# Will this change to a Trainium2 kernel pass its check?

The kernel runs 3 model parts in a row (granite350, mixerl, yuan) on the 8 cores of one Trainium2 chip. It is written with Tile and Bass and kept as a source tree under src/, which a build step joins into one file. The check builds it, runs it in the instruction-level simulator with the race detector on, and compares the outputs with a reference. The source before the change passes.

## The change

~~~diff
--- a/src/common/arena.py
+++ b/src/common/arena.py
@@ -12,7 +12,7 @@
     "g_y": ((8, 128), BF), "m_y": ((3, 128), BF), "part": ((3, 1024), BF), "parts": ((3, 8, 128), BF),
 }
 GRANITE_FRONT = {
-    "g_x": ((8, 1024), BF), "g_wqkv": ((8, 256), BF), "g_cs": ((8, 2, 32), BF),     "g_rstd": ((8,), F32), "g_junk": ((8, 128), BF), "g_xt": ((2, 8, 128), BF), "g_ss": ((8,), F32), "g_ssg0": ((8, 3), F32), "g_ssg1": ((8, 5), F32), "g_csr": ((2, 32), F32), "g_t1": ((3, 2, 32), F32), "g_t2": ((3, 2, 32), F32),
+    "g_x": ((8, 1024), BF), "g_wqkv": ((8, 256), BF), "g_cs": ((8, 2, 32), BF),     "g_rstd": ((8,), F32), "g_junk": ((8, 128), BF), "g_xt": ((2, 8, 128), BF), "g_ss": ((8,), F32), "g_ssg": ((8, 8), F32), "g_csr": ((2, 32), F32), "g_t1": ((3, 2, 32), F32), "g_t2": ((3, 2, 32), F32),
     "g_qk": ((2, 192), BF), "g_q": ((8, 2, 128), BF), "g_k": ((1024,), BF), "g_v": ((8, 66), BF), "g_nmx": ((2, 2), F32),
     "g_nm": ((2,), BF), "g_p": ((8, 2, 128), BF), "g_rs": ((2,), F32), "g_mixn": ((128,), BF),
 }
--- a/src/common/stream.py
+++ b/src/common/stream.py
@@ -1,8 +1,8 @@
-RING = 8
-def issue(k, n, load):
+RING, DEPTH = 16, 3
+def issue(k, n, load, depth=RING):
     ready, dst, src = load
-    if n >= RING:
-        k.nc.sync.wait_ge(k.ring[n % RING], 16 * (n // RING))
+    if n >= depth:
+        k.nc.sync.wait_ge(k.ring[(n - depth) % RING], 16 * ((n - depth) // RING + 1))
     if ready:
         k.nc.sync.wait_ge(*ready)
     k.nc.sync.dma_start(out=dst, in_=src).then_inc(k.ring[n % RING], 16)
--- a/src/granite350/plan.py
+++ b/src/granite350/plan.py
@@ -7,10 +7,10 @@
     "granite350_w_gate": (None, ALL), "granite350_w_up": (None, ALL), "granite350_w_down": (ALL, None), "granite350_g_m": (ALL,),
 }
 FIRST = 0
-LOAD = {"xs": 1, "rows": 2, "wqkv": 3, "cs": 9, "wo": 15, "wgu": 18, "wd": 22}
-X = [0, 6, 8, 16, 17, 20, 21, 23]
-ROWS_OF_OTHERS = [7, 11, 12, 13, 14]
-STATS = [(0, 3), (3, 8)]
+LOAD = {"wqkv": 1, "rows": 4, "cs": 5, "xs": 7, "wo": 15, "wgu": 18, "wd": 22}
+X = [0, 8, 9, 16, 17, 20, 21, 23]
+ROWS_OF_OTHERS = range(10, 15)
+STATS = [(0, 1), (1, 3), (3, 8)]
 OUT = [(0, 3), (3, 8)]
 COUNT = 24
 def loads(k):
@@ -23,9 +23,9 @@
         src = k.ins[name].rearrange("(c p) -> c p", p=P)
         return m.rows[ROWS[to] : ROWS[to] + src.shape[0], :], src
     cs = [(m.g_cs[:, :, i], rows(n)) for i, n in enumerate(("cos", "sin"))]
-    out = [x[0], (m.g_xs[:], rows("x")[:, :, bass.ds(core * P, P)]), row("g_a", "granite350_g_a")]
-    out += [(m.g_wqkv[:, :, 0:128], rows("w_q")), (m.g_wqkv[:, :, 128:192], rows("w_k")), (m.g_wqkv[:, :, 192:256], rows("w_v"))]
-    out += [x[1], row("g_m", "granite350_g_m"), x[2], *cs, row("b_tu", "mixerl_b_tu0"), row("b_td", "mixerl_b_td0"), row("b_up", "mixerl_b_c0up"), row("y_g", "yuan_g_m")]
+    out = [x[0], (m.g_wqkv[:, :, 0:128], rows("w_q")), (m.g_wqkv[:, :, 128:192], rows("w_k")), (m.g_wqkv[:, :, 192:256], rows("w_v"))]
+    out += [row("g_a", "granite350_g_a"), *cs, (m.g_xs[:], rows("x")[:, :, bass.ds(core * P, P)]), x[1], x[2]]
+    out += [row("g_m", "granite350_g_m"), row("b_tu", "mixerl_b_tu0"), row("b_td", "mixerl_b_td0"), row("b_up", "mixerl_b_c0up"), row("y_g", "yuan_g_m")]
     out += [(m.g_wo[:], rows("w_o")), x[3], x[4], (m.g_wgu[:, :, 0:256], rows("w_gate")), (m.g_wgu[:, :, 256:512], rows("w_up"))]
     out += [x[5], x[6], (m.g_wd[:], rows("w_down")), x[7]]
     assert len(out) == COUNT
--- a/src/granite350/scales.py
+++ b/src/granite350/scales.py
@@ -2,22 +2,29 @@
 from src.common.isa import F
 from src.common.stream import RING
 from src.granite350.config import EPS
-from src.granite350.plan import LOAD, STATS
+from src.granite350.plan import LOAD, STATS, X as LOADS_X
 def squares(k, g, at, left):
     nc, m = k.nc, k.t
     pe, act, dve, pool = at
-    n, (a, b) = LOAD["xs"], STATS[g]
+    n, (a, b) = (LOADS_X[0] if g == 0 else LOAD["xs"]), STATS[g]
     nc.scalar.wait_ge(k.ring[n % RING], 16 * (n // RING + 1))
+    if g == 0:
+        nc.scalar.activation(out=m.g_junk[:].rearrange("p t n -> p (t n)"), in_=m.g_x[:, 0], func=F.Square, scale=2.0**-5, accum_out=m.g_ss[:, 0:1]).then_inc(k.act, 1)
+        left["squares"] = (k.act, act + 1)
+        return pe, act + 1, dve, pool
+    nc.scalar.wait_ge(*left["squares"])
     for t in range(a, b):
         nc.scalar.activation(out=m.g_junk[:, t], in_=m.g_xs[:, t], func=F.Square, scale=2.0**-5, accum_out=m.g_ss[:, t : t + 1]).then_inc(k.act, 1)
     nc.gpsimd.wait_ge(k.act, act + b - a)
-    to = (m.g_ssg0, m.g_ssg1)[g]
-    exchange.gather(k, to[:], m.g_ss[:, a:b], k.ss_in[g])
+    exchange.gather(k, m.g_ssg[:, :, a:b], m.g_ss[:, a:b], k.ss_in[g - 1])
     return pe, act + b - a, dve, pool
 def scales(k, g, at, left):
     m, (a, b) = k.t, STATS[g]
-    sums = (m.g_ssg0, m.g_ssg1)[g][:].rearrange("p r t -> p t r")
-    at = rms.scale(k, at, sums, m.g_rstd[:, a:b], EPS, (k.ss_in[g], exchange.PIECE))
+    if g == 0:
+        k.nc.vector.wait_ge(*left["squares"])
+        at = rms.inverse_root(k, at, m.g_ss[:, 0:1], m.g_rstd[:, 0:1], EPS)
+    else:
+        at = rms.scale(k, at, m.g_ssg[:, :, a:b].rearrange("p r t -> p t r"), m.g_rstd[:, a:b], EPS, (k.ss_in[g - 1], exchange.PIECE))
     for t in range(a, b):
         left["rstd", t] = (k.pool, at[3])
     return at
--- a/src/mixerl/channels.py
+++ b/src/mixerl/channels.py
@@ -29,9 +29,9 @@
 def up(k, j, at, left):
     nc, m = k.nc, k.t
     pe, act, dve, pool = at
-    n = LOAD["wup"]
     b = k.banks[HIDDEN[j]][:, 0 : TILES * P]
-    nc.tensor.wait_ge(k.ring[n % RING], 16 * (n // RING + 1))
+    for n in range(LOAD["wup"], LOAD["wup"] + 8 if j == 0 else LOAD["wup"]):
+        nc.tensor.wait_ge(k.ring[n % RING], 16 * (n // RING + 1))
     nc.tensor.wait_ge(k.h2_in, exchange.PIECE)
     nc.tensor.wait_ge(*left["bank", HIDDEN[j]])
     group.product(nc, b, [(m.m_wup[:, r, j * P : j * P + P], m.m_h2g[:, r]) for r in range(8)]).then_inc(k.pe, 1)
@@ -43,8 +43,8 @@
     nc, m = k.nc, k.t
     pe, act, dve, pool = at
     banks = (MIXED_UP, HIDDEN[0:2], HIDDEN[2:4])[i]
-    n = LOAD["wdn"]
-    nc.tensor.wait_ge(k.ring[n % RING], 16 * (n // RING + 1))
+    for n in range(LOAD["wdn"], LOAD["wdn"] + 8 if i == 0 else LOAD["wdn"]):
+        nc.tensor.wait_ge(k.ring[n % RING], 16 * (n // RING + 1))
     for half, b in enumerate(banks):
         nc.tensor.wait_ge(*left["bank", b])
         for j in range(4):
--- a/src/mixerl/plan.py
+++ b/src/mixerl/plan.py
@@ -4,14 +4,18 @@
 SPEC = {f"mixerl_{n}": (ALL,) for n in ("g_t0", "b_t0", "g_c0", "b_c0", "b_c0up", "b_c0down")}
 SPEC |= {"mixerl_w_c0up": (None, ALL), "mixerl_w_c0down": (ALL, None)}
 FIRST = before.FIRST + before.COUNT
-LOAD = {"vec": FIRST, "wtu": FIRST + 5, "wtd": FIRST + 6, "wup": FIRST + 7, "wdn": FIRST + 8}
-COUNT = 9
+LOAD = {"vec": FIRST, "wtu": FIRST + 5, "wtd": FIRST + 8, "wup": FIRST + 10, "wdn": FIRST + 18}
+COUNT = 26
 def loads(k):
     m = k.t
     g = {n[len("mixerl_") :]: v for n, v in k.ins.items() if n.startswith("mixerl_")}
     rows = lambda name: g[name].rearrange("(c p) n -> p c n", p=P)
     out = [(m.m_row[0:1, i], g[n].rearrange("(o n) -> o n", o=1)) for i, n in enumerate(("g_t0", "b_t0", "g_c0", "b_c0", "b_c0down"))]
-    out += [(m.m_wtu[:], rows("w_tu0")), (m.m_wtd[:], rows("w_td0")), (m.m_wup[:], rows("w_c0up")), (m.m_wdn[:], rows("w_c0down"))]
+    for to, name, at_once in ((m.m_wtu, "w_tu0", 1), (m.m_wtd, "w_td0", 2), (m.m_wup, "w_c0up", 1)):
+        blocks = to.shape[1]
+        out += [(to[:, c : c + at_once], rows(name)[:, c : c + at_once]) for c in range(0, blocks, at_once)]
+    for c in range(4):
+        out += [(m.m_wdn[:, c, a : a + 512], rows("w_c0down")[:, c, a : a + 512]) for a in (0, 512)]
     assert len(out) == COUNT
     return out
 
--- a/src/mixerl/tokens.py
+++ b/src/mixerl/tokens.py
@@ -7,8 +7,8 @@
 def up(k, at, left):
     nc, m = k.nc, k.t
     pe, act, dve, pool = at
-    n = LOAD["wtu"]
-    nc.tensor.wait_ge(k.ring[n % RING], 16 * (n // RING + 1))
+    for n in range(LOAD["wtu"], LOAD["wtu"] + 3):
+        nc.tensor.wait_ge(k.ring[n % RING], 16 * (n // RING + 1))
     for i in range(TILES):
         nc.tensor.wait_ge(*left["h", 0, i])
         for j, b in enumerate(HIDDEN):
@@ -26,9 +26,9 @@
 def down(k, i, at, left):
     nc, m = k.nc, k.t
     pe, act, dve, pool = at
-    n = LOAD["wtd"]
     bank = MIXED_UP[i % 2]
-    nc.tensor.wait_ge(k.ring[n % RING], 16 * (n // RING + 1))
+    for n in (LOAD["wtd"], LOAD["wtd"] + 1):
+        nc.tensor.wait_ge(k.ring[n % RING], 16 * (n // RING + 1))
     nc.tensor.wait_ge(*left["u"])
     nc.tensor.wait_ge(*left["bank", bank])
     b = k.banks[bank][:, 0:P]
--- a/src/order.py
+++ b/src/order.py
@@ -1,6 +1,6 @@
 ORDER = [
-    ("consts",), ("turn", 0), ("prepare",), ("squares", 0), ("scales", 0), ("turn", 1), ("project", 0), ("others",), ("squares", 1), ("project", 1),
-    ("split", 0), ("peak", 0, 0), ("split", 1), ("turn", 2), ("scales", 1), ("row", 0), ("turn", 3), ("peak", 1, 0), ("project", 2), ("weights", 0),
+    ("consts",), ("turn", 0), ("prepare",), ("squares", 0), ("squares", 1), ("scales", 0), ("scales", 1), ("turn", 1), ("project", 0), ("others",), ("squares", 2), ("project", 1),
+    ("split", 0), ("peak", 0, 0), ("split", 1), ("turn", 2), ("scales", 2), ("row", 0), ("turn", 3), ("peak", 1, 0), ("project", 2), ("weights", 0),
     ("norm", 0), ("row", 1), ("split", 2), ("project", 3), ("mix", 0), ("peak", 2, 0), ("send", 0), ("weights", 1), ("norm", 1), ("split", 3),
     ("peak", 2, 1), ("turn", 4), ("mix", 1), ("turn", 5), ("send", 1), ("row", 2), ("resid", 0), ("project", 4), ("rturn", 0), ("peak", 3, 0),
     ("weights", 2), ("norm", 2), ("peak", 3, 1), ("resid", 1), ("project", 5), ("row", 3), ("rturn", 1), ("mix", 2), ("split", 4), ("gate", 0),
--- a/src/schedule.py
+++ b/src/schedule.py
@@ -12,16 +12,13 @@
     "mhand": mixer_finish.hand_over, "msend": mixer_finish.send,
     "fold": fold.fold, "yscale": gate.scales, "ygate": gate.gate, "yhid": gate.hidden, "yturn": gate.turn, "ydn": down.down, "yadd": down.add,
 }
-GAP = 3
 def run(k):
+    for n, load in enumerate(granite_plan.loads(k)):
+        stream.issue(k, n, (None, *load))
+    for n, load in enumerate([(None, *load) for load in mixer_plan.loads(k)] + yuan_plan.loads(k), mixer_plan.FIRST):
+        stream.issue(k, n, load, stream.DEPTH)
     left = {("bank", b): (k.pe, 0) for b in range(8)}
     at = (0, 0, 0, 0)
-    for n, load in enumerate(granite_plan.loads(k), granite_plan.FIRST):
-        stream.issue(k, n, (None, *load))
-    later = [(None, *load) for load in mixer_plan.loads(k)] + yuan_plan.loads(k)
-    for i, (what, *args) in enumerate(order.ORDER):
+    for what, *args in order.ORDER:
         at = STEPS[what](k, *args, at, left)
-        if i % GAP == 0 and i // GAP < len(later):
-            k.nc.sync.wait_ge(k.pe, at[0])
-            stream.issue(k, mixer_plan.FIRST + i // GAP, later[i // GAP])
 
--- a/src/yuan/down.py
+++ b/src/yuan/down.py
@@ -7,7 +7,7 @@
     nc, m = k.nc, k.t
     pe, act, dve, pool = at
     banks = (4 * i + 1, 4 * i + 2) if h == 0 else (4 * i + 3, 4 * i)
-    for n in range(LOAD["wd"], LOAD["wd"] + 6):
+    for n in range(LOAD["wd"], LOAD["wd"] + 24 if (i, h) == (0, 0) else LOAD["wd"]):
         nc.tensor.wait_ge(k.ring[n % RING], 16 * (n // RING + 1))
     nc.tensor.wait_ge(*left["y turned", i])
     for q, b in enumerate(banks):
--- a/src/yuan/plan.py
+++ b/src/yuan/plan.py
@@ -5,7 +5,7 @@
 SPEC = {"yuan_w_gate": (None, ALL), "yuan_w_up": (None, ALL), "yuan_w_down": (ALL, None)}
 FIRST = before.FIRST + before.COUNT
 LOAD = {"w": FIRST, "wd": FIRST + 32}
-COUNT = 38
+COUNT = 56
 def loads(k):
     m = k.t
     out = []
@@ -14,7 +14,8 @@
             for i, n in enumerate(("yuan_w_gate", "yuan_w_up")):
                 ready = (k.fold, 2 * c - 3 + i) if half and c > 1 else None
                 out.append((ready, to[:, i * HIDDEN : i * HIDDEN + HIDDEN], k.ins[n][row : row + P]))
-    out += [(None, m.y_wd[0:n, j], k.ins["yuan_w_down"][a : a + n]) for j, (a, n) in enumerate(BLOCKS)]
+    for j, (a, n) in enumerate(BLOCKS):
+        out += [(None, m.y_wd[0:n, j, b : b + 512], k.ins["yuan_w_down"][a : a + n, b : b + 512]) for b in range(0, 2048, 512)]
     assert len(out) == COUNT
     return out
 
~~~

## Review

The diff changes RING from 8 to 16, splits loads over more queue entries and alters the waits on k.ring. Where in src/ is k.ring allocated, with how many semaphores, and which lines wait on it or import RING or LOAD?

~~~text
$ grep -rnE 'RING|\.ring|LOAD\b|ROWS_OF_OTHERS|LOADS_X|g_ssg|g_ss\b|ss_in' src
src/common/kit.py:3:from src.common.stream import RING
src/common/kit.py:8:    k.ring = [nc.alloc_semaphore(f"load{i}") for i in range(RING)]
src/common/kit.py:15:    k.ss_in = [nc.alloc_semaphore(f"ss_in{g}") for g in range(2)]
src/common/arena.py:15:    "g_x": ((8, 1024), BF), "g_wqkv": ((8, 256), BF), "g_cs": ((8, 2, 32), BF),     "g_rstd": ((8,), F32), "g_junk": ((8, 128), BF), "g_xt": ((2, 8, 128), BF), "g_ss": ((8,), F32), "g_ssg0": ((8, 3), F32), "g_ssg1": ((8, 5), F32), "g_csr": ((2, 32), F32), "g_t1": ((3, 2, 32), F32), "g_t2": ((3, 2
src/common/stream.py:1:RING = 8
src/common/stream.py:4:    if n >= RING:
src/common/stream.py:5:        k.nc.sync.wait_ge(k.ring[n % RING], 16 * (n // RING))
src/common/stream.py:8:    k.nc.sync.dma_start(out=dst, in_=src).then_inc(k.ring[n % RING], 16)
src/granite350/output.py:4:from src.common.stream import RING
src/granite350/output.py:6:from src.granite350.plan import LOAD
src/granite350/output.py:18:    n = LOAD["wo"]
src/granite350/output.py:19:    nc.tensor.wait_ge(k.ring[n % RING], 16 * (n // RING + 1))
src/granite350/output.py:23:    n = LOAD["xs"]
src/granite350/output.py:24:    nc.vector.wait_ge(k.ring[n % RING], 16 * (n // RING + 1))
src/granite350/front.py:4:from src.common.stream import RING
src/granite350/front.py:5:from src.granite350.plan import LOAD, X as LOADS_X
src/granite350/front.py:9:    bank, n = FRONT[t % 2], LOADS_X[t]
src/granite350/front.py:12:    nc.tensor.wait_ge(k.ring[n % RING], 16 * (n // RING + 1))
src/granite350/front.py:35:        for n in (LOAD["cs"], LOAD["cs"] + 1):
src/granite350/front.py:36:            nc.vector.wait_ge(k.ring[n % RING], 16 * (n // RING + 1))
src/granite350/plan.py:10:LOAD = {"xs": 1, "rows": 2, "wqkv": 3, "cs": 9, "wo": 15, "wgu": 18, "wd": 22}
src/granite350/plan.py:12:ROWS_OF_OTHERS = [7, 11, 12, 13, 14]
src/granite350/ffn.py:4:from src.common.stream import RING
src/granite350/ffn.py:6:from src.granite350.plan import LOAD
src/granite350/ffn.py:15:    for n in (LOAD["wgu"], LOAD["wgu"] + 1):
src/granite350/ffn.py:16:        nc.tensor.wait_ge(k.ring[n % RING], 16 * (n // RING + 1))
src/granite350/ffn.py:40:    n = LOAD["wd"]
src/granite350/ffn.py:41:    nc.tensor.wait_ge(k.ring[n % RING], 16 * (n // RING + 1))
src/granite350/prepare.py:4:from src.common.stream import RING
src/granite350/prepare.py:5:from src.granite350.plan import LOAD, ROWS_OF_OTHERS
src/granite350/prepare.py:9:    n = LOAD["rows"]
src/granite350/prepare.py:10:    nc.tensor.wait_ge(k.ring[n % RING], 16 * (n // RING + 1))
src/granite350/prepare.py:13:    for n in range(LOAD["wqkv"], LOAD["wqkv"] + 3):
src/granite350/prepare.py:14:        nc.vector.wait_ge(k.ring[n % RING], 16 * (n // RING + 1))
src/granite350/prepare.py:22:    for n in ROWS_OF_OTHERS:
src/granite350/prepare.py:23:        nc.tensor.wait_ge(k.ring[n % RING], 16 * (n // RING + 1))
src/granite350/scales.py:3:from src.common.stream import RING
src/granite350/scales.py:5:from src.granite350.plan import LOAD, STATS
src/granite350/scales.py:9:    n, (a, b) = LOAD["xs"], STATS[g]
src/granite350/scales.py:10:    nc.scalar.wait_ge(k.ring[n % RING], 16 * (n // RING + 1))
(72 lines in all)
~~~

The grep showed k.ring sized from RING at kit.py line 8 and two ss_in semaphores at line 15; prepare.py waits at lines 10, 14 and 23 by LOAD and ROWS_OF_OTHERS, whose numbers the diff rewrites. Hazards so far: a wait that names the wrong load, a ring count that two loads can reach. From the ROWS_OF_OTHERS result: what does prepare.py read after those waits?

~~~text
$ cat -n src/granite350/prepare.py | sed -n '1,50p'
1	from src.common import columns
2	from src.common.arena import PEAKS
3	from src.common.isa import A
4	from src.common.stream import RING
5	from src.granite350.plan import LOAD, ROWS_OF_OTHERS
6	def fold(k, at, left):
7	    nc, m = k.nc, k.t
8	    nc.tensor.wait_ge(*left["ident"])
9	    n = LOAD["rows"]
10	    nc.tensor.wait_ge(k.ring[n % RING], 16 * (n // RING + 1))
11	    pe, act, dve, pool = columns.turn(k, 0, k.banks[PEAKS], at)
12	    left["bank", PEAKS] = (k.dve, dve)
13	    for n in range(LOAD["wqkv"], LOAD["wqkv"] + 3):
14	        nc.vector.wait_ge(k.ring[n % RING], 16 * (n // RING + 1))
15	    nc.vector.wait_ge(k.dve, dve)
16	    for c in range(8):
17	        nc.vector.tensor_scalar(out=m.g_wqkv[:, c], in0=m.g_wqkv[:, c], scalar1=columns.col(k, "g_a", c), scalar2=None, op0=A.mult).then_inc(k.dve, 1)
18	    left["w_qkv"] = (k.dve, dve + 8)
19	    return pe, act, dve + 8, pool
20	def others(k, at, left):
21	    nc = k.nc
22	    for n in ROWS_OF_OTHERS:
23	        nc.tensor.wait_ge(k.ring[n % RING], 16 * (n // RING + 1))
24	    nc.tensor.wait_ge(*left["bank", PEAKS])
25	    at = columns.turn(k, 1, k.banks[PEAKS], at)
26	    left["columns"] = left["bank", PEAKS] = (k.dve, at[2])
27	    return at
~~~

The new RING of 16 adds 8 semaphores. Which semaphores does kit.py allocate, and what else depends on RING there?

~~~text
$ cat -n src/common/kit.py | sed -n '1,60p'
1	from types import SimpleNamespace
2	from src.common import arena
3	from src.common.stream import RING
4	def open_kit(tc, ins):
5	    nc = tc.nc
6	    k = SimpleNamespace(tc=tc, nc=nc, ins=ins, t=arena.open_slab(nc), banks=arena.open_banks(nc))
7	    k.pe, k.act, k.dve, k.pool = (nc.alloc_semaphore(n) for n in ("pe", "act", "dve", "pool"))
8	    k.ring = [nc.alloc_semaphore(f"load{i}") for i in range(RING)]
9	    k.sent, k.told, k.posted = (nc.alloc_semaphore(n) for n in ("sent", "told", "posted"))
10	    for name in ("mix", "x1", "parts"):
11	        setattr(k, name + "_in", [nc.alloc_semaphore(f"{name}_in{s}") for s in range(3)])
12	        setattr(k, name + "_ok", [nc.alloc_semaphore(f"{name}_ok{s}") for s in range(3)])
13	    k.stat_in = [nc.alloc_semaphore(f"stat_in{n}") for n in range(2)]
14	    k.y0_in, k.y2_in = ([nc.alloc_semaphore(f"{n}{i}") for i in range(2)] for n in ("y0_in", "y2_in"))
15	    k.ss_in = [nc.alloc_semaphore(f"ss_in{g}") for g in range(2)]
16	    k.y1_in, k.h2_in, k.yt_in = (nc.alloc_semaphore(n) for n in ("y1_in", "h2_in", "yt_in"))
17	    k.fold, k.end = nc.alloc_semaphore("fold"), nc.alloc_semaphore("end")
18	    k.stored = {n: nc.alloc_semaphore(n) for n in ("g_yall0", "g_yall1", "m_yall", "y_yall0", "y_yall1")}
19	    return k
~~~

prepare.py lines 20-23 wait for loads 10 to 14 under the new numbers, and kit.py lines 7-18 allocate one ring semaphore per RING entry beside the others. schedule.py loses its wait on k.pe. Following the tile tables in the arena.py hunk: where are the m_ and y_ weights placed, and over which tiles?

~~~text
$ cat -n src/common/arena.py | sed -n '1,80p'
1	from types import SimpleNamespace
2	from src.common.isa import BANK, BF, F32, P
3	CONSTS = {
4	    "ident": ((128,), BF), "mask": ((128,), BF), "mask_t": ((2, 128), BF), "ones": ((128,), F32), "neg": ((128,), F32),
5	    "onesb": ((128,), BF), "negb": ((128,), BF), "half": ((8,), F32), "rows": ((128,), BF), "cols": ((60,), F32),
6	}
7	GRANITE_W = {"g_wo": ((8, 128), BF), "g_wgu": ((8, 512), BF), "g_wd": ((2, 1024), BF)}
8	MIXER_W = {"m_wtu": ((3, 512), BF), "m_wtd": ((4, 384), BF), "m_wup": ((8, 512), BF), "m_wdn": ((4, 1024), BF), "m_row": ((5, 128), BF), "m_vec": ((5, 128), BF)}
9	YUAN_W = {"y_w": ((8, 1376), BF), "y_wd": ((6, 2048), BF), "y_stage": ((2, 1376), BF), "y_fold": ((2, 688), F32)}
10	KEPT = {
11	    "m_bs": ((2, 3, 6), F32), "m_bg": ((2, 3, 8, 6), F32), "g_yall0": ((8, 384), BF), "g_yall1": ((8, 640), BF),
12	    "g_y": ((8, 128), BF), "m_y": ((3, 128), BF), "part": ((3, 1024), BF), "parts": ((3, 8, 128), BF),
13	}
14	GRANITE_FRONT = {
15	    "g_x": ((8, 1024), BF), "g_wqkv": ((8, 256), BF), "g_cs": ((8, 2, 32), BF),     "g_rstd": ((8,), F32), "g_junk": ((8, 128), BF), "g_xt": ((2, 8, 128), BF), "g_ss": ((8,), F32), "g_ssg0": ((8, 3), F32), "g_ssg1": ((8, 5), F32), "g_csr": ((2, 32), F32), "g_t1": ((3, 2, 32), F32), "g_t2": ((3, 2, 32), F32),
16	    "g_qk": ((2, 192), BF), "g_q": ((8, 2, 128), BF), "g_k": ((1024,), BF), "g_v": ((8, 66), BF), "g_nmx": ((2, 2), F32),
17	    "g_nm": ((2,), BF), "g_p": ((8, 2, 128), BF), "g_rs": ((2,), F32), "g_mixn": ((128,), BF),
18	}
19	GRANITE_FFN = {
20	    "g_xs": ((8, 128), BF), "g_mix": ((8, 128), BF), "g_mixg": ((3, 8, 128), BF), "g_x1n": ((8, 128), F32), "g_x1b": ((2, 128), BF),
21	    "g_junk1": ((8, 128), BF), "g_x1": ((8, 65), F32), "g_x1g": ((3, 8, 65), F32), "g_hr": ((8,), F32), "g_cc": ((8,), F32),
22	    "g_th": ((256,), F32), "g_tmp": ((256,), F32), "g_hid": ((256,), BF), "g_hidt": ((2, 128), BF),
23	}
24	MIXER = {
25	    "m_mv": ((3, 2), F32), "m_rs": ((3,), F32), "m_h": ((3, 128), F32), "m_hb": ((3, 128), BF),
26	    "m_u": ((4, 128), BF), "m_x2": ((3, 128), F32), "m_h2t": ((384,), BF), "m_h2g": ((8, 384), BF), "m_hid": ((4, 384), BF),
27	    "m_yall": ((3, 8, 128), BF), "m_junk": ((2, 128), BF), "y_t": ((130,), F32), "y_g": ((8, 130), F32),
28	}
29	YUAN = {
30	    "y_hr": ((2,), F32), "y_cc": ((2,), F32), "y_th": ((2, 688), F32), "y_tmp": ((2, 688), F32), "y_hid": ((2, 688), BF),
31	    "y_hidt": ((2, 6, 128), BF), "y_y": ((2, 2, 128), BF), "y_yall0": ((2, 8, 128), BF), "y_yall1": ((2, 8, 128), BF),
32	}
33	LAYOUT = [
34	    ("consts", CONSTS, None), ("granite_w", GRANITE_W, None), ("mixer_w", MIXER_W, None), ("yuan_w", YUAN_W, None), ("kept", KEPT, None),
35	    ("front", GRANITE_FRONT, None), ("ffn", GRANITE_FFN, None), ("mixer", MIXER, "front"), ("yuan", YUAN, "ffn"),
36	]
37	SIZE = {BF: 2, F32: 4}
38	FRONT, PEAKS, WEIGHTS, MIXED, GATE = (0, 1), 2, (3, 4), 5, (6, 7)
39	HIDDEN, MIXED_UP = (0, 1, 2, 3), (4, 5)
40	def bytes_of(shape, dtype):
41	    n = SIZE[dtype]
42	    for d in shape:
43	        n *= d
44	    return (n + 31) // 32 * 32
45	def offsets():
46	    base, end, out = {}, 0, {}
47	    for region, tensors, on in LAYOUT:
48	        at = base[region] = end if on is None else base[on]
49	        for name, (shape, dtype) in tensors.items():
50	            out[name] = at
51	            at += bytes_of(shape, dtype)
52	        end = max(end, at)
53	    return out, end
54	def slab_of(nc):
55	    return nc.sbuf_tensor("slab", [P, offsets()[1] // 4], F32)
56	def open_slab(nc):
57	    table, size = offsets()
58	    start = nc.sbuf_base - size
59	    assert start % 32 == 0
60	    return SimpleNamespace(
61	        **{name: nc.alloc_sbuf_tensor_at(name, [P, *shape], dtype, offset=start + table[name])
62	           for _, tensors, _ in LAYOUT for name, (shape, dtype) in tensors.items()})
63	def open_banks(nc):
64	    return [nc.alloc_psum_tensor(f"bank{i}", [P, BANK], F32) for i in range(8)]
~~~

arena.py lines 33-36 put mixer_w and yuan_w in regions of their own; g_ssg takes 256 bytes, as 96 plus 160 did. The stream.py hunk opens a further hazard: load 24 waits for load 21, yet increments ring[8] like load 8. What do the docs say about completion order on a DMA queue and about shared semaphores?

~~~text
$ grep -rnE '[Ff][Ii][Ff][Oo]|in order|out of order|same queue|semaphore race|complet(e|ion|es) (in|out)' docs
(library or docs, not printed)
~~~

The grep answers with 05-dma-engines.md lines 131, 425 and 427, among others; line 427 names the full count of a DMA's completion semaphore as what shows that its data has landed. Loads 24 to 36 share ring entries with loads 8 to 20, where no sync wait for the latter is visible in the stream.py hunk. Where does lib/concourse say how its detector orders such increments?

~~~text
$ grep -rnE 'semaphore race|[Ss]em(aphore)?.{0,40}race|race.{0,50}sem(aphore)?|[Ff][Ii][Ff][Oo].{0,60}(queue|DMA|dma)|same.{0,10}queue' lib/concourse
(library or docs, not printed)
~~~

The lib grep pointed to bass_interp.py line 2868, a replay by the detector before the increment, and integration.py line 438, a rejection about signals; neither line says how DMA increments on one queue are ordered. Which lines of bass_interp.py and of the stubs describe the detector's rules for waits and increments?

~~~text
$ grep -rnE '[Rr]ace.?[Dd]etect|vector clock|happens.before|concurrent.{0,30}(inc|signal|update)' lib/concourse
(library or docs, not printed)
~~~

The grep pointed to race_detector.pyi, lines 2, 75 and 112-241; bass_interp.py gave no rule in the printed lines, so the rule for increments is still not shown. Does the class in that stub state how increments of one DMA queue are ordered, or what makes a wait ambiguous?

~~~text
$ cat -n lib/concourse/race_detector.pyi | sed -n '108,187p'
(library or docs, not printed)
~~~

The stub, lines 125-143, has a method by which a DMA's completion also proves the accesses of packets at or below a given position on each listed ring: their reads, and under a flag their writes. Ambiguous waits it does not define. Which callers set that flag, and does a plain sync-engine load get it?

~~~text
$ grep -rnE 'proves_earlier_writes|prove_dma_ring_prefix|\bSOW\b|strict.?order' lib/concourse
(library or docs, not printed)
~~~

The grep found no caller in the Python files of lib/concourse; the two names stand in the stub, so which loads get the write proof is not shown there. The earlier docs result pointed to 05-dma-engines.md lines 425-427. Do the lines around them give the full ordering rule?

~~~text
$ cat -n docs/trainium-docs/engines/05-dma-engines.md | sed -n '408,450p'
(library or docs, not printed)
~~~

Lines 423-427 of 05-dma-engines.md say that, for two descriptors in the same queue of the same SDMA engine, completion of the later one guarantees the read of the earlier but not its write, and that the issuing engine should await the earlier DMA's completion semaphore ahead of issuing one that depends on it. The diff also leaves open whether the sync engine has another duty behind yuan's k.fold waits, and whether gather and inverse_root fit. Which src/ lines use nc.sync or k.fold, or define gather or inverse_root?

~~~text
$ grep -rnE 'nc\.sync|k\.fold|def (gather|inverse_root|scale|turn|issue)|PIECE =|stream\.' src
src/main.py:22:            nc.sync.dma_start(out=outs[0].rearrange("(t p) (r d) -> p r t d", p=128, r=8)[:, :, a:b], in_=tiles[:].rearrange("p r (t d) -> p r t d", d=128))
src/main.py:23:        nc.sync.dma_start(out=outs[1].rearrange("(t p) d -> p t d", p=128), in_=m.m_yall[:].rearrange("p t r d -> p t (r d)"))
src/main.py:25:            nc.sync.dma_start(out=outs[2][i * 128 : i * 128 + 128], in_=tiles[:].rearrange("p h r d -> p (h r d)"))
src/schedule.py:20:        stream.issue(k, n, (None, *load))
src/schedule.py:25:            k.nc.sync.wait_ge(k.pe, at[0])
src/schedule.py:26:            stream.issue(k, mixer_plan.FIRST + i // GAP, later[i // GAP])
src/common/kit.py:17:    k.fold, k.end = nc.alloc_semaphore("fold"), nc.alloc_semaphore("end")
src/common/stream.py:2:def issue(k, n, load):
src/common/stream.py:5:        k.nc.sync.wait_ge(k.ring[n % RING], 16 * (n // RING))
src/common/stream.py:7:        k.nc.sync.wait_ge(*ready)
src/common/stream.py:8:    k.nc.sync.dma_start(out=dst, in_=src).then_inc(k.ring[n % RING], 16)
src/common/rms.py:2:def inverse_root(k, at, x, out, eps):
src/common/rms.py:9:def scale(k, at, sums, out, eps, landed):
src/common/columns.py:5:def turn(k, g, bank, at):
src/common/exchange.py:2:def gather(k, out, mine, landed, pattern="R p f -> S p R f", **sizes):
src/common/pe.py:5:def turn(nc, out, blocks, ident):
src/granite350/output.py:35:def turn(k, t, at, left):
src/granite350/front.py:6:def turn(k, t, at, left):
src/granite350/plan.py:20:    core = k.nc.sync.partition_id()
src/granite350/ffn.py:26:def turn(k, t, at, left):
src/granite350/scales.py:17:def scales(k, g, at, left):
src/mixerl/norm.py:29:def scale(k, n, at, left):
src/yuan/gate.py:5:def scales(k, i, at, left):
src/yuan/gate.py:15:    nc.tensor.wait_ge(k.fold, 16)
src/yuan/gate.py:29:def turn(k, i, at, left):
src/yuan/plan.py:15:                ready = (k.fold, 2 * c - 3 + i) if half and c > 1 else None
src/yuan/fold.py:15:            nc.scalar.wait_ge(k.fold, 2 * c - 1 + i)
src/yuan/fold.py:20:        nc.vector.scalar_tensor_tensor(out=m.y_w[:, c, cols], in0=m.y_stage[:, c % 2, cols], scalar=columns.col(k, "y_g", 8 + c), in1=m.y_fold[:, i], op0=A.mult, op1=A.add).then_inc(k.fold, 1)
~~~

The grep placed nc.sync in stream.py, schedule.py, plan.py line 20 and main.py lines 22-25; inverse_root exists in rms.py. It did not show argument fit, sizes of gather or the fold order, which stay open. front.py lines 9-12, from the first grep, wait by LOADS_X. What does the waiter of load 8 on ring[8] read, and does any wait there tie it to load 24?

~~~text
$ cat -n src/granite350/front.py | sed -n '1,45p'
1	from src.common import pe as group
2	from src.common.arena import FRONT
3	from src.common.isa import A, BF, P
4	from src.common.stream import RING
5	from src.granite350.plan import LOAD, X as LOADS_X
6	def turn(k, t, at, left):
7	    nc, m = k.nc, k.t
8	    pe, act, dve, pool = at
9	    bank, n = FRONT[t % 2], LOADS_X[t]
10	    b, to = k.banks[bank][:].bitcast(BF), m.g_xt[:, t % 2].rearrange("p c n -> p (c n)")
11	    nc.tensor.wait_ge(*left["ident"])
12	    nc.tensor.wait_ge(k.ring[n % RING], 16 * (n // RING + 1))
13	    nc.tensor.wait_ge(*left["bank", bank])
14	    group.turn(nc, b, [m.g_x[:, t, c * P : c * P + P] for c in range(8)], m.ident).then_inc(k.pe, 1)
15	    if t % 2 == 0:
16	        nc.vector.wait_ge(k.pe, pe + 1)
17	        nc.vector.tensor_copy(to, b).then_inc(k.dve, 1)
18	        left["x turned", t] = left["bank", bank] = (k.dve, dve + 1)
19	        return pe + 1, act, dve + 1, pool
20	    nc.scalar.wait_ge(k.pe, pe + 1)
21	    nc.scalar.copy(to, b).then_inc(k.act, 1)
22	    left["x turned", t] = left["bank", bank] = (k.act, act + 1)
23	    return pe + 1, act + 1, dve, pool
24	def project(k, t, at, left):
25	    nc, m = k.nc, k.t
26	    pe, act, dve, pool = at
27	    bank = FRONT[t % 2]
28	    qkv = k.banks[bank][:, 0:256]
29	    rstd = m.g_rstd[:, t : t + 1]
30	    nc.tensor.wait_ge(*left["x turned", t])
31	    nc.tensor.wait_ge(*left["w_qkv"])
32	    group.product(nc, qkv, [(m.g_xt[:, t % 2, c], m.g_wqkv[:, c]) for c in range(8)]).then_inc(k.pe, 1)
33	    nc.vector.wait_ge(*left["rstd", t])
34	    if t == 0:
35	        for n in (LOAD["cs"], LOAD["cs"] + 1):
36	            nc.vector.wait_ge(k.ring[n % RING], 16 * (n // RING + 1))
37	    nc.vector.tensor_scalar(out=m.g_csr[:], in0=m.g_cs[:, t], scalar1=rstd, scalar2=None, op0=A.mult).then_inc(k.dve, 1)
38	    nc.vector.wait_ge(k.pe, pe + 1)
39	    nc.vector.tensor_scalar(out=m.g_v[:, t, 0:64], in0=qkv[:, 192:256], scalar1=rstd, scalar2=None, op0=A.mult).then_inc(k.dve, 1)
40	    z = qkv[:, 0:192].rearrange("p (h s n) -> p h s n", h=3, s=2)
41	    cos = m.g_csr[:, 0:1].unsqueeze(1).broadcast_to([P, 3, 2, 32])
42	    sin = m.g_csr[:, 1:2].broadcast_to([P, 3, 32])
43	    nc.vector.wait_ge(k.dve, dve + 1)
44	    nc.vector.tensor_tensor(out=m.g_t1[:], in0=z, in1=cos, op=A.mult).then_inc(k.dve, 1)
45	    nc.vector.tensor_tensor(out=m.g_t2[:, :, 0], in0=z[:, :, 1], in1=sin, op=A.mult).then_inc(k.dve, 1)
~~~

front.py lines 12-14 wait for 16 on ring[8] before reading x tile 1 (load 8), and nothing there ties this to load 24. Does the check report the reuse of the ring entries?

## Verdict

1. The change makes RING 16, renumbers the loads, splits weights, and issues all loads up front, with depth 16 for granite and 3 later.
2. Before, load n waited for load n-8 on the same semaphore (stream.py lines 4-5), so increments of one entry never overlapped.
3. Now load 24 waits for load 21 on ring[5], but increments ring[8], as load 8 does. Loads 16 to 23 waited for loads 0 to 7, so at load 24 the sync engine has not waited for load 8. The same holds for loads 25 to 36 against 9 to 20; the removed k.pe wait in schedule.py gave further order.
4. The reader is front.py lines 12-14: TensorE waits for 16 on ring[8], then reads g_x tile 1. prepare.py lines 22-23 wait likewise on ring[10] to ring[14] for loads 10 to 14, which loads 26 to 30 can reach.
5. Queue order is not taken to close this: 05-dma-engines.md line 427 says that placing a DMA and one dependent on it on the same queue does not replace the wait on the first one's semaphore. The stub has a write proof under a flag; whether plain loads get it was not shown.
6. Memory: arena.py lines 33-36 give mixer and yuan weights their own regions; g_ssg takes 256 bytes, as 96 plus 160 did. Renumbered X, cs and ROWS_OF_OTHERS match the new list.
7. Open, weighed lower: the inverse_root arguments, the strided gather, and whether sync waits on k.fold can block. The semaphore race is likely reported first.

Forecast: semaphore race.

## The check

~~~text
tile_stack_granite350_mixerl_yuan.py: 36 modules, 1043 lines
E   concourse.bass_interp.WorkerRaceCondition: Worker process crashed during simulation: 1 (exit code 1), 2 (exit code 1), 3 (exit code 1), 4 (exit code 1), 5 (exit code 1), 6 (exit code 1), 7 (exit code 1), 8 (exit code 1)
E   Worker 1 raised bass_rust.SemaphoreRace: SP (I-222) increments semaphore 115:load10 from 16 to 32 and is not ordered after PE (I-498)'s wait for it >= 16, which can be met by SP (I-195) (incremented it to 16) and also by this update: on hardware the wait may pass after either.
E   (The other workers' errors are in this exception's `raised`, and on stderr.)
1 failed
~~~

## Finding the cause

The check named load10: load 26 raises it to 32, unordered against the PE wait for 16, which load 10 also meets. Whether a sync wait for load 26's predecessor also leaves the k.fold waits free to pass was open. From the grep's fold.py lines 15 and 20: which loads does each fold wait for, and in what order?

~~~text
$ cat -n src/yuan/fold.py | sed -n '1,30p'
1	from src.common import columns
2	from src.common.isa import A, F
3	from src.common.stream import RING
4	from src.yuan.config import HIDDEN
5	from src.yuan.plan import LOAD
6	def fold(k, c, at, left):
7	    nc, m = k.nc, k.t
8	    pe, act, dve, pool = at
9	    nc.scalar.wait_ge(*left["columns"])
10	    nc.vector.wait_ge(*left["columns"])
11	    for i in range(2):
12	        cols, n = slice(i * HIDDEN, i * HIDDEN + HIDDEN), LOAD["w"] + 4 * c + i
13	        nc.scalar.wait_ge(k.ring[n % RING], 16 * (n // RING + 1))
14	        if c > 0:
15	            nc.scalar.wait_ge(k.fold, 2 * c - 1 + i)
16	        nc.scalar.activation(out=m.y_fold[:, i], in_=m.y_w[:, c, cols], func=F.Copy, scale=columns.col(k, "y_g", c)).then_inc(k.act, 1)
17	        n += 2
18	        nc.vector.wait_ge(k.ring[n % RING], 16 * (n // RING + 1))
19	        nc.vector.wait_ge(k.act, act + 1 + i)
20	        nc.vector.scalar_tensor_tensor(out=m.y_w[:, c, cols], in0=m.y_stage[:, c % 2, cols], scalar=columns.col(k, "y_g", 8 + c), in1=m.y_fold[:, i], op0=A.mult, op1=A.add).then_inc(k.fold, 1)
21	    return pe, act + 2, dve, pool
~~~

The stub lines 133-139 describe a proof that covers the packets at or below a given position on each listed ring. Whether the new depth test in the changed source also skips a wait that the former one made for small row loads is the open point. What does issue in the changed stream.py wait for now, line by line?

~~~text
$ cat -n src/common/stream.py | sed -n '1,12p'
1	RING, DEPTH = 16, 3
2	def issue(k, n, load, depth=RING):
3	    ready, dst, src = load
4	    if n >= depth:
5	        k.nc.sync.wait_ge(k.ring[(n - depth) % RING], 16 * ((n - depth) // RING + 1))
6	    if ready:
7	        k.nc.sync.wait_ge(*ready)
8	    k.nc.sync.dma_start(out=dst, in_=src).then_inc(k.ring[n % RING], 16)
~~~

The loads of yuan come after those of mixerl in the changed schedule.py, and the fold waits gate some of them. Their indexes against k.fold decide whether a wait in issue can block. From the plan.py hunk: what is the order of the yuan loads and which are gated?

~~~text
$ cat -n src/yuan/plan.py | sed -n '1,22p'
1	from src.common.isa import P
2	from src.mixerl import plan as before
3	from src.yuan.config import BLOCKS, HIDDEN
4	ALL = ("core_a", "core_b", "hbm")
5	SPEC = {"yuan_w_gate": (None, ALL), "yuan_w_up": (None, ALL), "yuan_w_down": (ALL, None)}
6	FIRST = before.FIRST + before.COUNT
7	LOAD = {"w": FIRST, "wd": FIRST + 32}
8	COUNT = 56
9	def loads(k):
10	    m = k.t
11	    out = []
12	    for c in range(8):
13	        for half, to, row in ((0, m.y_w[:, c], c * P), (1, m.y_stage[:, c % 2], 1024 + c * P)):
14	            for i, n in enumerate(("yuan_w_gate", "yuan_w_up")):
15	                ready = (k.fold, 2 * c - 3 + i) if half and c > 1 else None
16	                out.append((ready, to[:, i * HIDDEN : i * HIDDEN + HIDDEN], k.ins[n][row : row + P]))
17	    for j, (a, n) in enumerate(BLOCKS):
18	        out += [(None, m.y_wd[0:n, j, b : b + 512], k.ins["yuan_w_down"][a : a + n, b : b + 512]) for b in range(0, 2048, 512)]
19	    assert len(out) == COUNT
20	    return out
~~~

fold.py lines 14-20 and plan.py line 15 agree: for c above 1, the y_stage load i of block c waits for fold i of block c-2, count 2c-3+i; the y_w loads have no k.fold wait. Changed stream.py lines 4-5 wait for load n-depth and for no other load; with depth 3 that is not the load that last used the entry. Does the check pass once issue also awaits the former user of the same ring entry?

The message names load10: the load that takes it from 16 to 32 is unordered against a PE wait for 16. That load is number 26, since 26 % 16 is 10, and the first is load 10, the g_m row, awaited at prepare.py lines 22-23 through ROWS_OF_OTHERS. Before the change, issue waited for load n-RING on the same entry. Changed stream.py lines 4-5 wait for load n-depth only. With depth 3, loads 24, 25 and 26 wait for loads 21, 22 and 23; loads 16 to 23 had waited for loads 0 to 7. The sync engine so never waits for loads 8 to 20 before loads 24 to 36 increment their entries again. Worker 1's message did not name loads 24 and 25, likely because the detector credits full-width loads by ring order.

~~~diff
--- a/src/common/stream.py
+++ b/src/common/stream.py
@@ -1,8 +1,9 @@
 RING, DEPTH = 16, 3
 def issue(k, n, load, depth=RING):
     ready, dst, src = load
-    if n >= depth:
-        k.nc.sync.wait_ge(k.ring[(n - depth) % RING], 16 * ((n - depth) // RING + 1))
+    for back in sorted({depth, RING}):
+        if n >= back:
+            k.nc.sync.wait_ge(k.ring[(n - back) % RING], 16 * ((n - back) // RING + 1))
     if ready:
         k.nc.sync.wait_ge(*ready)
     k.nc.sync.dma_start(out=dst, in_=src).then_inc(k.ring[n % RING], 16)
~~~

Load 26 now waits for load 10 before its increment, and loads 24 to 36 wait likewise for loads 8 to 20, so the SemaphoreRace should vanish. The added waits name earlier loads, so no cycle is expected. The check likely passes; the gather and inverse_root lines remain unread.

~~~text
tile_stack_granite350_mixerl_yuan.py: 36 modules, 1044 lines
Relative error of output 0 in the simulator: 1.579e-03
Relative error of output 1 in the simulator: 3.311e-03
Relative error of output 2 in the simulator: 4.403e-03
1 passed
~~~

## Why

Among the loads, the changed issue in src/common/stream.py waited before load n for load n-depth alone, while load n increments k.ring[n % 16]. With depth 3, load 26 waited for load 23 and then raised load10 from 16 to 32, not ordered after the PE wait for 16 there, which load 10 is meant to meet. The check raised SemaphoreRace on load10. With the wait for load n-16 added beside the one for load n-3, it passed. Loads 24 and 25 reuse the entries of loads 8 and 9 in the same way; the runs do not show why the message named load10. In these runs, reuse of entry load10 failed where issue waited for a different, more recent load alone, and ring reuse held where issue first waited for the load that had last used the entry.

Read before the verdict: src/granite350/prepare.py:1-50, src/common/kit.py:1-60, src/common/arena.py:1-80, lib/concourse/race_detector.pyi:108-187, docs/trainium-docs/engines/05-dma-engines.md:408-450, src/granite350/front.py:1-45.
